# Will this change to a Trainium2 kernel pass its check?

The kernel runs 3 model parts in a row (w2v, aftf, olmo1) on the 8 cores of one Trainium2 chip. It is written with Tile and Bass and kept as a source tree under src/, which a build step joins into one file. The check builds it, runs it in the instruction-level simulator with the race detector on, and compares the outputs with a reference. The source before the change passes.

## The change

~~~diff
--- a/src/common/arena.py
+++ b/src/common/arena.py
@@ -17,7 +17,7 @@
         check(plan)
         base = nc.lookup_mloc(slab).addr
         self.t = {n: nc.alloc_sbuf_tensor_at(n, list(s), t, offset=base + o) for n, (o, s, t, _, _) in plan.items()}
-        for name, shape in (("y0_root", [1280, 1024]), ("y1_root", [512, 1024]), ("y2_root0", [256, 1024]), ("y2_root1", [256, 1024])):
+        for name, shape in (("y0_root", [1280, 1024]), ("y1_root0", [256, 1024]), ("y1_root1", [256, 1024]), ("y2_root0", [256, 1024]), ("y2_root1", [256, 1024])):
             self.t[name] = nc.dram_tensor(name, shape, BF16)
         self.pair = [nc.alloc_psum_tensor(f"pair{i}", [128, 2, 512], F32) for i in range(PAIRS)]
     def __getitem__(self, name):
--- a/src/schedule.py
+++ b/src/schedule.py
@@ -89,7 +89,7 @@
         mlp.run(K, B, (3,), (0, 1))
         fold = olmo1_fold.Fold(K, 1)
         olmo1_fold.steps(K, fold, 8)
-    with exchange.round_of(K, 6, "p2_0_d0", "p2_0_d1", "z3_d", "pB_d0", "pB_d1", "y0_root"):
+    with exchange.round_of(K, 7, "p2_0_d0", "p2_0_d1", "z3_d", "pB_d0", "pB_d1", "y0_root", "y1_root0"):
         mlp.run(K, C, range(4), range(4), loads=olmo1_load.gate_up(K, "gate10", "gate11"))
         scatter(K, "p2_0_d0", "p2_0_s0")
         mlp.run(K, C, downs=range(4, 8))
@@ -97,6 +97,7 @@
         mlp.run(K, B, downs=(2, 3, 4), beside=fold, every=2)
         finish.run(K, C, ("stg2", 2))
         stores.send_stripes(K, a["y0_root"], w2v.A.stripes, a["yA"])
+        stores.send_rows(K, a["y1_root0"], a["y2"][0:32, :])
         olmo1_enter.run(K, a["y2"])
         mlp.run(K, B, downs=(5, 6))
         olmo1_enter.columns(K)
@@ -109,13 +110,13 @@
         z3()
         scatter(K, "pB_d0", "pB_s0")
         scatter(K, "pB_d1", "pB_s1")
-    names = ("p2_1_d0", "p2_1_d1", "p3_d0", "p3_d1", "y0_root", "y1_root", "y2_root0", "y2_root1")
+    names = ("p2_1_d0", "p2_1_d1", "p3_d0", "p3_d1", "y0_root", "y1_root1", "y2_root0", "y2_root1")
     with exchange.round_of(K, 8, *names):
         gateup.quarter(K, 0, olmo1_load.down(K, "dn00", "dn01"))
         for q in range(1, 4):
             gateup.quarter(K, q)
         load_(K, "olmo1_3", olmo1_load.down(K, "dn10", "dn11"))
-        stores.store(K, *stores.stripe_moves(K, a["y0_root"], w2v.A.stripes))
+        stores.store(K, *stores.stripe_moves(K, a["y0_root"], w2v.A.stripes), (K.outs[1][0:256, :], a["y1_root0"][:, :]))
         mlp.run(K, D, downs=range(8))
         scatter(K, "p2_1_d0", "p2_1_s0")
         scatter(K, "p2_1_d1", "p2_1_s1")
@@ -129,10 +130,11 @@
         down.total(K, 0)
         stores.send_rows(K, a["y2_root0"], a["y3"][:, 0:1024])
         finish.run(K, D)
-        stores.send_stripes(K, a["y1_root"], ((0, 1), (256, 1)), a["y2"])
+        stores.send_rows(K, a["y1_root1"], a["y2"][32:64, :])
         down.total(K, 1)
         stores.send_rows(K, a["y2_root1"], a["y3"][:, 1024:2048])
-    stores.store(K, (K.outs[2][:, 0:1024], a["y2_root0"][:, :]), *((K.outs[1][:, c : c + 512], a["y1_root"][:, c : c + 512]) for c in (0, 512)))
+    stores.store(K, (K.outs[2][:, 0:1024], a["y2_root0"][:, :]))
+    stores.store(K, (K.outs[1][256:512, :], a["y1_root1"][:, :]))
     stores.store(K, (K.outs[2][:, 1024:2048], a["y2_root1"][:, :]))
 def gather(K, dst, src, later=False):
     return exchange.gather(K, K.A[dst][:, :, :], K.A[src][:, :, :], later)
~~~

## Review

The diff replaces y1_root by y1_root0 and y1_root1, raises the round of 6 transfers that fills y0_root to 7 (round 6 below; the round of 8 transfers is round 8) and moves half of the y2 rows earlier. What stands before and after those hunks in src/schedule.py, and which step writes y2 ahead of the new send?

~~~text
$ cat -n src/schedule.py | sed -n '66,145p'
66	        aftf_load.cast(K)
67	    with exchange.round_of(K, 5, "x1_d", "hB_d", "mix2_d", "h2_d0", "h2_d1"):
68	        finish.run(K, A, ("stg2", 0))
69	        enter.run(K, a["yA"])
70	        project.matmuls(K, B)
71	        project.columns(K, aftf_groups.ENTER)
72	        x1 = gather(K, "x1_d", "x1_s", later=True)
73	        project.norm(K, B)
74	        project.columns(K, B)
75	        x1()
76	        gather(K, "hB_d", "hB_s")
77	        near.flip(K)
78	        olmo1_fold.steps(K, fold)
79	        warm.run(K, 12)
80	        mix.run(K, aftf_load.late(K) + olmo1_load.gate_up(K, "up11"))
81	        scatter(K, "mix2_d", "mix2_s")
82	        mlp.run(K, B, (0, 1))
83	        project.matmuls(K, P, olmo1_load.gate_up(K, "up10"))
84	        project.norm(K, P)
85	        mlp.run(K, B, (2,))
86	        for p in (C, D):
87	            project.columns(K, p)
88	            gather(K, p.hd, p.h)
89	        mlp.run(K, B, (3,), (0, 1))
90	        fold = olmo1_fold.Fold(K, 1)
91	        olmo1_fold.steps(K, fold, 8)
92	    with exchange.round_of(K, 6, "p2_0_d0", "p2_0_d1", "z3_d", "pB_d0", "pB_d1", "y0_root"):
93	        mlp.run(K, C, range(4), range(4), loads=olmo1_load.gate_up(K, "gate10", "gate11"))
94	        scatter(K, "p2_0_d0", "p2_0_s0")
95	        mlp.run(K, C, downs=range(4, 8))
96	        scatter(K, "p2_0_d1", "p2_0_s1")
97	        mlp.run(K, B, downs=(2, 3, 4), beside=fold, every=2)
98	        finish.run(K, C, ("stg2", 2))
99	        stores.send_stripes(K, a["y0_root"], w2v.A.stripes, a["yA"])
100	        olmo1_enter.run(K, a["y2"])
101	        mlp.run(K, B, downs=(5, 6))
102	        olmo1_enter.columns(K)
103	        z3 = gather(K, "z3_d", "z3_s", later=True)
104	        mlp.run(K, B, downs=(7,))
105	        mlp.run(K, D, range(4))
106	        down.residual(K)
107	        olmo1_fold.steps(K, fold)
108	        warm.run(K, 20)
109	        z3()
110	        scatter(K, "pB_d0", "pB_s0")
111	        scatter(K, "pB_d1", "pB_s1")
112	    names = ("p2_1_d0", "p2_1_d1", "p3_d0", "p3_d1", "y0_root", "y1_root", "y2_root0", "y2_root1")
113	    with exchange.round_of(K, 8, *names):
114	        gateup.quarter(K, 0, olmo1_load.down(K, "dn00", "dn01"))
115	        for q in range(1, 4):
116	            gateup.quarter(K, q)
117	        load_(K, "olmo1_3", olmo1_load.down(K, "dn10", "dn11"))
118	        stores.store(K, *stores.stripe_moves(K, a["y0_root"], w2v.A.stripes))
119	        mlp.run(K, D, downs=range(8))
120	        scatter(K, "p2_1_d0", "p2_1_s0")
121	        scatter(K, "p2_1_d1", "p2_1_s1")
122	        finish.run(K, B)
123	        stores.send_stripes(K, a["y0_root"], w2v.B.stripes, a["yB"])
124	        for c in range(4):
125	            down.part(K, c)
126	            if c % 2:
127	                scatter(K, f"p3_d{c // 2}", f"p3_s{c // 2}")
128	        stores.store(K, *stores.stripe_moves(K, a["y0_root"], w2v.B.stripes))
129	        down.total(K, 0)
130	        stores.send_rows(K, a["y2_root0"], a["y3"][:, 0:1024])
131	        finish.run(K, D)
132	        stores.send_stripes(K, a["y1_root"], ((0, 1), (256, 1)), a["y2"])
133	        down.total(K, 1)
134	        stores.send_rows(K, a["y2_root1"], a["y3"][:, 1024:2048])
135	    stores.store(K, (K.outs[2][:, 0:1024], a["y2_root0"][:, :]), *((K.outs[1][:, c : c + 512], a["y1_root"][:, c : c + 512]) for c in (0, 512)))
136	    stores.store(K, (K.outs[2][:, 1024:2048], a["y2_root1"][:, :]))
137	def gather(K, dst, src, later=False):
138	    return exchange.gather(K, K.A[dst][:, :, :], K.A[src][:, :, :], later)
139	def scatter(K, dst, src, later=False):
140	    return exchange.scatter(K, K.A[dst][:, :, :], K.A[src][:, :, :], later)
~~~

Lines 92 to 99 show finish.run(K, C) before the stripe send of yA; which code writes y2 was not shown. Hazards so far: y2 rows sent before they are written, y2 bytes reused, round counts, queue order. Where are round_of, send_rows and the y2 and y1_root tiles defined and used across src/?

~~~text
$ grep -rnE 'def (round_of|send_rows|send_stripes|store|stripe_moves|gather|scatter)\b|y1_root|y2_root|"y2"|"y3"|"yB"|\.y2\b' src
src/olmo1/down.py:23:            step = nc.tensor.transpose(ps[:, 32 * n : 32 * n + 32], a["y2"][0:32, 128 * n : 128 * n + 128], a["ident"][0:32, 0:32])
src/olmo1/down.py:26:        s.last(s.pe, a["y2"], a["ident"])
src/olmo1/down.py:30:    parts, res, yT, y, ident = a[f"p3_d{h}"], a["y1T"], a[f"y3T{h}"], a["y3"], a["ident"]
src/olmo1/plan.py:20:    "y3": (121 * KB, (32, 2048), BF16, 17, 17),
src/schedule.py:100:        olmo1_enter.run(K, a["y2"])
src/schedule.py:112:    names = ("p2_1_d0", "p2_1_d1", "p3_d0", "p3_d1", "y0_root", "y1_root", "y2_root0", "y2_root1")
src/schedule.py:123:        stores.send_stripes(K, a["y0_root"], w2v.B.stripes, a["yB"])
src/schedule.py:130:        stores.send_rows(K, a["y2_root0"], a["y3"][:, 0:1024])
src/schedule.py:132:        stores.send_stripes(K, a["y1_root"], ((0, 1), (256, 1)), a["y2"])
src/schedule.py:134:        stores.send_rows(K, a["y2_root1"], a["y3"][:, 1024:2048])
src/schedule.py:135:    stores.store(K, (K.outs[2][:, 0:1024], a["y2_root0"][:, :]), *((K.outs[1][:, c : c + 512], a["y1_root"][:, c : c + 512]) for c in (0, 512)))
src/schedule.py:136:    stores.store(K, (K.outs[2][:, 1024:2048], a["y2_root1"][:, :]))
src/schedule.py:137:def gather(K, dst, src, later=False):
src/schedule.py:139:def scatter(K, dst, src, later=False):
src/common/arena.py:20:        for name, shape in (("y0_root", [1280, 1024]), ("y1_root", [512, 1024]), ("y2_root0", [256, 1024]), ("y2_root1", [256, 1024])):
src/common/exchange.py:7:def round_of(K, transfers, *filled):
src/common/exchange.py:21:def gather(K, dst, src, later=False):
src/common/exchange.py:24:def scatter(K, dst, src, later=False):
src/common/stores.py:3:def send_stripes(K, dst, stripes, src):
src/common/stores.py:7:def send_rows(K, dst, src):
src/common/stores.py:9:def store(K, *moves):
src/common/stores.py:13:def stripe_moves(K, src, stripes):
src/aftf/groups.py:8:        wdn="wdn2", ps=f"p2_{h}_s", pd=f"p2_{h}_d", x="xC", y="y2",
src/aftf/plan.py:29:    "y2": (42 * KB, (64, 1024), BF16, 15, 17),
src/w2v/plan.py:44:    "yB": (195 * KB, (96, 1024), BF16, 13, 14),
~~~

The grep put round_of at src/common/exchange.py:7 and placed y2 in src/aftf/plan.py:29 at 42 KB, shape (64, 1024), steps 15 to 17. How does round_of count transfers, and what do filled names, gather and scatter wait on?

~~~text
$ cat -n src/common/exchange.py | sed -n '1,75p'
1	from contextlib import contextmanager
2	from concourse import mybir
3	from concourse.replica_groups import get_cc_xor_peer_info
4	from src.common.section import whole
5	from src.common.types import CORES, GROUPS
6	@contextmanager
7	def round_of(K, transfers, *filled):
8	    outs = [whole(K.A[n]) for n in filled]
9	    with K.tc.collective(replica_groups=GROUPS, shared_outs=outs, sems=transfers) as cc:
10	        K.round = (cc, iter(cc.sems))
11	        yield
12	        assert next(K.round[1], None) is None, "the round has transfers left"
13	def send(K, dst, src, later, **how):
14	    cc, sems = K.round
15	    arrived = next(sems)
16	    with K.nc.named_scope("send_" + src.tensor.name):
17	        inc = cc.remote_dma_broadcast_einops(dst, src, remote_sem=arrived, **how)
18	        if later:
19	            return lambda: cc.wait_inc(arrived, inc, acquire=[dst], block_collective=True)
20	        cc.wait_inc(arrived, inc, acquire=[dst])
21	def gather(K, dst, src, later=False):
22	    flat = src if len(src.shape) == 2 else src.rearrange("p k t -> p (k t)")
23	    return send(K, dst, flat, later, repeat="R p c -> S p R c")
24	def scatter(K, dst, src, later=False):
25	    return send(K, dst, src, later, rearrange="R p S c -> S p R c")
26	def to_root(K, dst, parts):
27	    cc, sems = K.round
28	    arrived = next(sems)
29	    for place, src in parts(0):
30	        K.nc.sync.dma_start(out=place, in_=src)
31	    for arm in K.tc.SwitchCoreId([mybir.EngineType.Pool], n=128):
32	        rank = arm.logical % CORES
33	        if rank:
34	            peer = get_cc_xor_peer_info(arm.logical, rank)
35	            for place, src in parts(rank):
36	                cc.remote_dma(place, src, remote_sem=arrived, pid=peer.peer_pid, routing_id=peer.peer_routing_id, dma_engine_mask=peer.peer_dma_mask)
37	        else:
38	            masks = [get_cc_xor_peer_info(arm.logical + r, r).peer_dma_mask for r in range(1, CORES)]
39	            cc.wait_entry_barrier(synchronizes=[whole(dst)])
40	            cc.wait_inc(arrived, len(parts(0)) * sum(m.bit_count() for m in masks), acquire=[whole(dst)])
~~~

The grep put send_rows at src/common/stores.py:7 beside send_stripes at line 3 and store at line 9. On which queue do these run, what regions do they write on the root core, and what do they wait on?

~~~text
$ cat -n src/common/stores.py | sed -n '1,40p'
1	from src.common import exchange
2	from src.w2v.config import rows
3	def send_stripes(K, dst, stripes, src):
4	    def parts(rank):
5	        return [(rows(dst, first, step, 32 * rank, 32), src[32 * h : 32 * h + 32, :]) for h, (first, step) in enumerate(stripes)]
6	    exchange.to_root(K, dst, parts)
7	def send_rows(K, dst, src):
8	    exchange.to_root(K, dst, lambda rank: [(dst[32 * rank : 32 * rank + 32, :], src)])
9	def store(K, *moves):
10	    with K.tc.If(K.rank == 0):
11	        for dst, src in moves:
12	            K.nc.sync.dma_start(out=dst, in_=src)
13	def stripe_moves(K, src, stripes):
14	    return [(rows(K.outs[0], first, step, 0, 256), rows(src, first, step, 0, 256)) for first, step in stripes]
~~~

The lines show one semaphore per transfer, wait_entry_barrier and wait_inc called in the root's arm of a Pool switch, and row 32*rank in both send forms; the sync queue carries the root's own copy. Lines 91 and 107 of schedule.py leave fold work around the new send. On which engines and tiles does src/olmo1/fold.py work?

~~~text
$ cat -n src/olmo1/fold.py | sed -n '1,50p'
1	from src.common.section import section
2	from src.common.types import ALU
3	class Fold:
4	    def __init__(self, K, c):
5	        self.K, self.c, self.i, self.scaled, self.added = K, c, 0, [], []
6	        self.todo = [(w, k) for w in ("up", "gate") for k in range(8)]
7	    def into(self, s, _):
8	        self.s = s
9	    def step(self):
10	        if self.i < len(self.todo):
11	            self.scaled.append(self.scale(*self.todo[self.i]))
12	        if 0 < self.i <= len(self.todo):
13	            self.add(*self.todo[self.i - 1])
14	        self.i += 1
15	    def scale(self, w, k):
16	        s, a, nc = self.s, self.K.A, self.K.nc
17	        high, g, t = a[f"{w}{self.c}1"], a["vec3"], a[f"ft{self.c}{self.i % 3}"]
18	        s.last(s.dve, high, g, t)
19	        s.dve.wait(*self.added[-2:-1])
20	        return s.dve.tick(nc.vector.tensor_scalar(out=t[:, :], in0=high[:, k, :], scalar1=g[:, 8 + k : 9 + k], scalar2=None, op0=ALU.mult))
21	    def add(self, w, k):
22	        s, a, nc = self.s, self.K.A, self.K.nc
23	        low, g, t = a[f"{w}{self.c}0"], a["vec3"], a[f"ft{self.c}{(self.i - 1) % 3}"]
24	        s.dve.wait(self.scaled[self.i - 1])
25	        s.last(s.dve, low, g, t)
26	        self.added.append(s.dve.tick(nc.vector.scalar_tensor_tensor(out=low[:, k, :], in0=low[:, k, :], scalar=g[:, k : k + 1], in1=t[:, :], op0=ALU.mult, op1=ALU.add)))
27	def steps(K, fold, n=None):
28	    left = len(fold.todo) + 1 - fold.i
29	    n = left if n is None else min(n, left)
30	    if not n:
31	        return
32	    with section(K, f"fold{fold.c}{fold.i}") as s:
33	        fold.into(s, None)
34	        for _ in range(n):
35	            fold.step()
~~~

The first grep gave y2 in src/aftf/plan.py:29 at 42 KB and y3 in src/olmo1/plan.py:20, with two step numbers each. Which tiles of src/olmo1/plan.py lie at 42 KB and up, and at which steps do they begin and end?

~~~text
$ cat -n src/olmo1/plan.py | sed -n '1,45p'
1	from src.common.types import BF16, F32
2	KB = 1024
3	AT = {"gate00": 0, "gate01": 8, "up00": 46, "up01": 54, "gate10": 16, "gate11": 54, "up10": 8, "up11": 54}
4	SPAN = {"gate00": (2, 15), "up00": (2, 15), "gate01": (2, 8), "up01": (2, 8), "gate10": (11, 16), "up10": (9, 16), "gate11": (13, 15), "up11": (9, 12)}
5	DOWN = {"dn00": (70, 13), "dn01": (78, 13), "dn10": (165, 16), "dn11": (26, 16)}
6	PLAN = {
7	    **{n: (o * KB, (128, 8, 512), BF16, *SPAN[n]) for n, o in AT.items()},
8	    **{n: (o * KB, (128, 2, 2048), BF16, since, 17) for n, (o, since) in DOWN.items()},
9	    **{f"ft0{i}": ((16 + i) * KB, (128, 512), BF16, 6, 8) for i in range(3)},
10	    **{f"ft1{i}": ((102 + i) * KB, (128, 512), BF16, 9, 15) for i in range(3)},
11	    "z3_s": (67 * KB, (128, 8, 32), BF16, 15, 16),
12	    "z3_d": (135 * KB, (128, 8, 256), BF16, 11, 16),
13	    **{f"hid3_s{q}": ((62 + q) * KB, (128, 2, 256), BF16, 16, 17) for q in range(4)},
14	    "sg0": (193 * KB, (128, 256), F32, 16, 16),
15	    "sg1": (194 * KB, (128, 256), F32, 16, 16),
16	    "y1T": (66 * KB, (128, 256), BF16, 15, 17),
17	    **{f"p3_s{h}": ((102, 114)[h] * KB, (128, 8, 256), BF16, 17, 17) for h in range(2)},
18	    **{f"p3_d{h}": ((127 + 4 * h) * KB, (128, 8, 256), BF16, 16, 17) for h in range(2)},
19	    **{f"y3T{h}": ((67 * KB + 512, 66 * KB + 512)[h], (128, 256), BF16, 17, 17) for h in range(2)},
20	    "y3": (121 * KB, (32, 2048), BF16, 17, 17),
21	    "vec3": (197 * KB + 320, (128, 16), F32, 0, 15),
22	    "vec3_b": (197 * KB + 384, (128, 16), BF16, 0, 5),
23	}
~~~

src/olmo1/fold.py:14-26 puts fold on DVE with s.last and ticks kept across sections; src/olmo1/plan.py:3-20 puts none of its tiles at 42 to 44 KB. Still open: the writer of y2, other tiles there, and section bookkeeping. Where are p.y, finish and section defined, and which plans name offsets from 40 to 44 KB?

~~~text
$ grep -rnE 'p\.y\b|import .*finish|import .*olmo1_enter|as olmo1_enter|class Section|def (section|whole|last|tick|wait|check)\b|\(4[0-4] \* KB|gpsimd|nc\.sync|\bdef run\(K, p' src
src/olmo1/load.py:5:    K.nc.gpsimd.tensor_copy(K.A["vec3"][:, :], K.A["vec3_b"][:, :])
src/schedule.py:5:from src.common import arena, consts, exchange, finish, mlp, project, stores, warm
src/schedule.py:8:from src.olmo1 import enter as olmo1_enter
src/common/section.py:2:ENGINES = ("tensor", "scalar", "vector", "gpsimd")
src/common/section.py:3:def whole(t):
src/common/section.py:8:    def tick(self, step):
src/common/section.py:12:    def wait(self, *marks):
src/common/section.py:17:class Section:
src/common/section.py:20:        self.sp = Clock(self, nc.sync, None)
src/common/section.py:25:    def last(self, clock, *tensors):
src/common/section.py:35:def section(K, name):
src/common/arena.py:9:def check(plan):
src/common/stream.py:13:                K.nc.sync.wait_ge(sem, n)
src/common/stream.py:15:            K.nc.sync.dma_start(out=dst, in_=src, allow_slow_non_contiguous=bool(slow)).then_inc(sem, 16)
src/common/mlp.py:47:def run(K, p, ups=(), downs=(), beside=None, loads=(), every=1):
src/common/project.py:28:        s.pool.tick(nc.gpsimd.tensor_tensor(out=x[:, :], in0=x[:, :], in1=a[p.after][0:T, :], op=ALU.add))
src/common/consts.py:11:    K.nc.gpsimd.memset(K.A["power"][:, :], -0.5)
src/common/consts.py:14:    nc.gpsimd.memset(f[:, :], 0.0)
src/common/consts.py:15:    nc.gpsimd.affine_select(out=f[:, :], in_=f[:, :], pattern=[[-1, 128]], compare_op=ALU.not_equal, fill=1.0, base=0, channel_multiplier=1)
src/common/consts.py:16:    nc.gpsimd.tensor_copy(b[:, :], f[:, :])
src/common/consts.py:17:    nc.gpsimd.memset(K.A["ones"][:, :], 1.0)
src/common/finish.py:3:def run(K, p, stats=None):
src/common/finish.py:5:    x, y, rows = a[p.x], a[p.y], slice(p.at, p.at + T)
src/common/finish.py:6:    with section(K, f"finish_{p.y}{p.at}") as s:
src/common/exchange.py:30:        K.nc.sync.dma_start(out=place, in_=src)
src/common/context.py:19:        self.rank = self.nc.sync.partition_id()
src/common/norms.py:11:    s.pool.wait(s.pool.tick(nc.gpsimd.tensor_scalar(out=v, in0=v, scalar1=float(eps), scalar2=None, op0=ALU.add)))
src/common/norms.py:12:    return s.pool.tick(nc.gpsimd.tensor_tensor(out=v, in0=v, in1=power, op=ALU.pow))
src/common/norms.py:15:    return s.pool.tick(nc.gpsimd.tensor_scalar(out=sc[:, 14:15], in0=sc[:, 0:1], scalar1=sc[:, 1:2], scalar2=-1.0, op0=ALU.mult, op1=ALU.mult))
src/common/stores.py:12:            K.nc.sync.dma_start(out=dst, in_=src)
src/aftf/near.py:15:            s.pool.tick(nc.gpsimd.affine_select(out=diag, in_=diag, pattern=[[-1, 128]], compare_op=ALU.is_ge, fill=0.0, base=0, channel_multiplier=1))
src/aftf/plan.py:4:    "pos": (42 * KB, (128, 4, 512), BF16, 0, 9),
src/aftf/plan.py:29:    "y2": (42 * KB, (64, 1024), BF16, 15, 17),
src/aftf/enter.py:12:        s.pool.tick(nc.gpsimd.tensor_tensor(out=a["xC"][:, :], in0=x[:, :], in1=a["bo2"][:, :], op=ALU.add))
src/aftf/load.py:13:    K.nc.gpsimd.tensor_copy(K.A["vec2"][:, 0:39], K.A["vec2_b"][:, 0:39])
src/w2v/load.py:33:    K.nc.gpsimd.tensor_copy(K.A["vec1"][:, c0:c1], K.A["vec1_b"][:, c0:c1])
~~~

The grep shows y2 at src/aftf/plan.py:29, pos at 42 KB ended at step 9, finish at src/common/finish.py:3-6 writing rows p.at on, and Section at src/common/section.py:17; other tiles near 42 KB stay unlisted. Which tensors does Section declare to Tile?

~~~text
$ cat -n src/common/section.py | sed -n '1,60p'
1	from contextlib import contextmanager
2	ENGINES = ("tensor", "scalar", "vector", "gpsimd")
3	def whole(t):
4	    return t[tuple(slice(None) for _ in t.shape)]
5	class Clock:
6	    def __init__(self, section, engine, sem):
7	        self.section, self.engine, self.sem, self.n, self.seen = section, engine, sem, 0, {}
8	    def tick(self, step):
9	        step.then_inc(self.sem, 1)
10	        self.n += 1
11	        return self, self.n
12	    def wait(self, *marks):
13	        for clock, n in marks:
14	            if clock.section is self.section and self.seen.get(clock, 0) < n:
15	                self.seen[clock] = n
16	                self.engine.wait_ge(clock.sem, n)
17	class Section:
18	    def __init__(self, nc, sems, done):
19	        self.done, self.at_end, self.loads = done, {}, {}
20	        self.sp = Clock(self, nc.sync, None)
21	        self.clocks = [Clock(self, getattr(nc, e), sem) for e, sem in zip(ENGINES, sems)]
22	        self.pe, self.act, self.dve, self.pool = self.clocks
23	    def free(self, mark, *tensors):
24	        self.done.setdefault((mark[0].sem, mark[1]), []).extend(map(whole, tensors))
25	    def last(self, clock, *tensors):
26	        for t in tensors:
27	            self.at_end[clock, t.name] = t
28	    def close(self):
29	        for (clock, _), t in self.at_end.items():
30	            self.free((clock, clock.n), t)
31	        for c in self.clocks:
32	            if c.n:
33	                self.done.setdefault((c.sem, c.n), [])
34	@contextmanager
35	def section(K, name):
36	    done = {}
37	    with K.nc.named_scope(name), K.tc.tile_critical(name=name, done=done):
38	        s = Section(K.nc, K.sems, done)
39	        yield s
40	        s.close()
~~~

Section bookkeeping stands in src/common/section.py; finish from src/common/finish.py:3 is the writer whose rows the earlier send reads. Which engine writes y2 rows there, does C stay within rows 0 to 31, and does later D work rewrite them?

~~~text
$ cat -n src/common/finish.py | sed -n '1,45p'
1	from src.common.section import section
2	from src.common.types import ALU
3	def run(K, p, stats=None):
4	    nc, a, T = K.nc, K.A, p.T
5	    x, y, rows = a[p.x], a[p.y], slice(p.at, p.at + T)
6	    with section(K, f"finish_{p.y}{p.at}") as s:
7	        for half in range(2):
8	            ps, cols = a.bank(2 * half), slice(512 * half, 512 * half + 512)
9	            pd = a[f"{p.pd}{half}"]
10	            for j in range(4):
11	                for r in range(8):
12	                    mm = nc.tensor.matmul(ps[rows, 128 * j : 128 * j + 128], lhsT=pd[:, r, T * j : T * j + T], rhs=a["ident"][:, :], start=r == 0, stop=r == 7)
13	            s.dve.wait(s.pe.tick(mm))
14	            done = s.dve.tick(nc.vector.tensor_tensor(out=y[rows, cols], in0=x[rows, cols], in1=ps[rows, :], op=ALU.add))
15	            if stats:
16	                s.dve.wait(done)
17	                s.dve.tick(nc.vector.bn_stats(out=a[stats[0]][rows, stats[1], 2 + 6 * half : 8 + 6 * half], in_=y[rows, cols]))
18	                s.last(s.dve, a[stats[0]])
19	            s.last(s.pe, pd, a["ident"])
20	        s.last(s.dve, x, y, a.pair[0], a.pair[1])
~~~

src/common/finish.py:5-14 writes y2 on DVE in rows p.at to p.at+T and declares y2 at line 20, so a D write stays outside C rows; C's p.at was not shown. Open: seven semaphores, acquisition, contiguous DMA. Which library lines allot collective semaphores, and order shared_outs and acquire?

~~~text
$ grep -rnE 'def collective\b|shared_outs|def wait_entry_barrier|def wait_inc|block_collective|65535|MAX_.*(SEM|ELEM|DESC)' lib/concourse
(library or docs, not printed)
~~~

The grep did not print the allotment or acquire code; z3 is gathered after the new send. Which rows does group C own, by the fields near src/aftf/groups.py:8 that finish.py:5 slices?

~~~text
$ cat -n src/aftf/groups.py | sed -n '1,30p'
1	from types import SimpleNamespace
2	from src.aftf.config import BA, BM, BUP, EPS, GA, GM, MINE
3	ENTER = SimpleNamespace(T=MINE, at=0, z="zg2", h="x1_s", vec="vec2", gain=GA, bias=BA, banks=(4, 5))
4	PROJECT = SimpleNamespace(T=MINE, mix="mix2_d", w="wo2", x="xC", z="zg2", scratch="stg2", row=1, eps=EPS, after="bd2")
5	def stripe(h):
6	    return SimpleNamespace(
7	        T=32, at=32 * h, z="zg2", h=f"h2_s{h}", vec="vec2", gain=GM, bias=BM, banks=((4, 5), (0, 2))[h], hd=f"h2_d{h}", wup="wup2", hid=f"hid2_{h}", bup=BUP,
8	        wdn="wdn2", ps=f"p2_{h}_s", pd=f"p2_{h}_d", x="xC", y="y2",
9	    )
10	STRIPES = (stripe(0), stripe(1))
~~~

src/aftf/groups.py:7-10 gives h 0 rows 0 to 31 with p2_0 and h 1 rows 32 to 63 with p2_1, matching both new sends. Next on y2 stands olmo1_enter, imported at schedule.py:8. Does it write y2 in place, and which engines would it hold behind the root's Pool wait?

~~~text
$ cat -n src/olmo1/enter.py | sed -n '1,45p'
1	from src.common import norms
2	from src.common.section import section
3	from src.olmo1.config import EPS
4	def run(K, y):
5	    nc, a = K.nc, K.A
6	    sc, z, x = a["stg2"][0:32, 2, :], a["zg2"], y[0:32, :]
7	    with section(K, "enter_olmo1") as s:
8	        ready = norms.mean_var(s, nc, sc)
9	        s.dve.wait(norms.rstd(s, nc, sc, EPS, a["power"][0:32, 0:1], ready))
10	        s.dve.tick(norms.normalize(nc, z[0:32, :], x, sc))
11	        s.last(s.dve, y, z, a["stg2"])
12	        s.last(s.pool, a["power"])
13	def columns(K):
14	    nc, a = K.nc, K.A
15	    z, z3 = a["zg2"], a["z3_s"]
16	    x = z[0:32, :].rearrange("p (f k) -> p f k", k=8)
17	    with section(K, "columns_olmo1") as s:
18	        for half, clock in enumerate((s.dve, s.act)):
19	            ps = a.half(4 + half)
20	            for k in range(4):
21	                step = nc.tensor.transpose(ps[:, 32 * k : 32 * k + 32], x[:, :, 4 * half + k], a["ident"][0:32, 0:32])
22	            clock.wait(s.pe.tick(step))
23	            copy = (nc.vector.tensor_copy, nc.scalar.copy)[half]
24	            step = copy(z3[:, 4 * half : 4 * half + 4, :], ps[:, 0:128].rearrange("p (k t) -> p k t", k=4))
25	            s.free(clock.tick(step), z3, a.pair[2])
26	        s.last(s.pe, z, a["ident"])
~~~

src/olmo1/enter.py:6-10 passes zg2 rows and y2 rows 0 to 31 to norms.normalize; its body was not shown, so the output being zg2 is likely. Line 9 runs norms.rstd, which norms.py:11-12 places on Pool, traced after the send. Semaphore allotment, acquire and large contiguous stores remain open. Does the changed kernel pass?

## Verdict

1. The change splits y1_root into two DRAM tensors, sends y2 rows 0 to 31 in round 6 and the rest in round 8, and stores row halves.
2. Contents: groups.py:7-10 ties h 0 to rows 0-31 and p2_0, h 1 to rows 32-63 and p2_1. finish.py:5-14 writes those rows on DVE, before each send (schedule.py:98, 131). send_rows writes at 32*rank, as stripes (0, 1) and (256, 1) did, so the output rows match. enter.py:10 likely writes zg2, leaving y2 intact.
3. Overwrite: the D write uses rows 32-63, disjoint from the early send. y2 stays planned for steps 15 to 17 (aftf/plan.py:29); no olmo1/plan.py tile lies at 42 to 44 KB. Other plans were not fully listed, but the read only moves earlier.
4. Counts: round 6 has seven transfers; exchange.py:15 takes one semaphore for each scatter or gather and line 28 one for each send to the root, and line 40 scales the announced count by len(parts(0)), one for each send of y2 rows. The library's allotment is unread: open.
5. Order: the send is traced before enter's Pool work and after both p2_0 scatters on every core, so no cycle shows. z3 opens later; fold.py:18-26 computes on DVE.
6. For reading y1_root0 in round 8, exchange.py:40 names it in acquire for the peers' rows, and the sync copy at line 30 is left to Tile's tracking. This weighs most; it is likely ordered but open in the library, as is the large contiguous store. Likely passes.

Forecast: passes.

## The check

~~~text
tile_stack_w2v_aftf_olmo1.py: 37 modules, 1237 lines
Relative error of output 0 in the simulator: 3.564e-03
Relative error of output 1 in the simulator: 4.761e-03
Relative error of output 2 in the simulator: 5.818e-03
1 passed
~~~

## What the pass rests on

The check passed, so the order between peers' arrivals and the round 8 store of y1_root0 held; the run does not show why. The acquire at src/common/exchange.py:40 is the candidate. Which lines of the library's tile.py define wait_inc, acquire and shared_outs?

~~~text
$ grep -rnE 'acquire|shared_outs|def wait_inc|def collective|def wait_entry_barrier|synchronizes' lib/concourse/tile.py
(library or docs, not printed)
~~~

The grep pointed to lib/concourse/tile.py:727 for wait_inc, with acquire described around 739 to 755, and line 1200 for the entry barrier. What exactly does acquire make later readers wait for?

~~~text
$ cat -n lib/concourse/tile.py | sed -n '727,806p'
(library or docs, not printed)
~~~

The grep also pointed to the block's text at lib/concourse/tile.py:629 to 692. Does leaving a collective block, or its shared_outs list, make later reads wait on arrivals even without acquire?

~~~text
$ cat -n lib/concourse/tile.py | sed -n '610,689p'
(library or docs, not printed)
~~~

By lib/concourse/tile.py:739 to 742, when a peer-written buffer stands in acquire, reads and writes of it that this core makes later are held until the arrivals. By 627 to 630 the token alone says nothing of data readiness; 611 to 616 name slots whose announced arrivals a ready signal waits for. Does that signal touch shared_outs, so that the y0_root reader is ordered behind it?

~~~text
$ grep -rnE 'shared_outs|_outs\b.*(release|synchron)|release=.*|barrier_sem\.(signal|wait)|ready signal' lib/concourse/tile.py
(library or docs, not printed)
~~~

The grep answered in part: lib/concourse/tile.py:2422 to 2500 builds the ready signal with a release list drawn from shared_ins and shared_outs. Does that release also hold this core's later reads, such as the y0_root store ahead of the y1_root0 store?

~~~text
$ cat -n lib/concourse/tile.py | sed -n '2412,2491p'
(library or docs, not printed)
~~~

lib/concourse/tile.py:2429 and 2480 to 2489 give the first ready signal shared_ins and shared_outs as its release, unless it is the signal between HBM siblings, and a list of slots to wait for; whether later reads of y0_root wait for that signal was not shown. Does the store of y1_root0 race with the peers' writes when the acquire names y1_root1 instead?

The acquire at src/common/exchange.py:40 makes later accesses of y1_root0 wait for the seven peers' rows; the store at src/schedule.py:119 of the changed file, issued on sync by src/common/stores.py:12, reads them. With the same count announced for y1_root1 instead, that store keeps its order behind the core's own copy at exchange.py:30 but loses the declared wait for the peers' writes at line 36. The race detector should report a RaceCondition on y1_root0, unless the y0_root stores ahead on sync already follow the round 8 ready signal.

~~~diff
--- a/src/common/exchange.py
+++ b/src/common/exchange.py
@@ -37,5 +37,6 @@
         else:
             masks = [get_cc_xor_peer_info(arm.logical + r, r).peer_dma_mask for r in range(1, CORES)]
             cc.wait_entry_barrier(synchronizes=[whole(dst)])
-            cc.wait_inc(arrived, len(parts(0)) * sum(m.bit_count() for m in masks), acquire=[whole(dst)])
+            held = whole(K.A["y1_root1"]) if whole(dst).tensor.name == "y1_root0" else whole(dst)
+            cc.wait_inc(arrived, len(parts(0)) * sum(m.bit_count() for m in masks), acquire=[held])
 
~~~

The build should succeed. In the run the race detector likely stops the root core with a RaceCondition on y1_root0, between a peer's remote write from exchange.py:36 and the root's store read at stores.py:12.

~~~text
tile_stack_w2v_aftf_olmo1.py: 37 modules, 1238 lines
Relative error of output 0 in the simulator: 3.564e-03
Relative error of output 1 in the simulator: 4.761e-03
Relative error of output 2 in the simulator: 5.818e-03
1 passed
~~~

The check passed under this patch, so no run shows that the store rests on the acquire of y1_root0; another order, likely the round 8 ready signal's wait, may cover that store. Whether the patch's test of the tensor's name matched was not shown. The remaining choice is the send's place behind finish of C at schedule.py:98. Does the early send fail when it precedes that write?

The change sends y2 rows 0 to 31 early, so it rests on the program order of src/schedule.py: finish.run(K, C) writes these rows on DVE (src/common/finish.py:14) before send_rows reads them. With the send traced ahead of finish, its read stands before that write. The own copy at src/common/exchange.py:30 and the remote sends at line 36 should then read bytes at 42 KB that were not written through y2, such as those of an earlier tile there.

~~~diff
--- a/src/schedule.py
+++ b/src/schedule.py
@@ -95,9 +95,9 @@
         mlp.run(K, C, downs=range(4, 8))
         scatter(K, "p2_0_d1", "p2_0_s1")
         mlp.run(K, B, downs=(2, 3, 4), beside=fold, every=2)
-        finish.run(K, C, ("stg2", 2))
         stores.send_stripes(K, a["y0_root"], w2v.A.stripes, a["yA"])
         stores.send_rows(K, a["y1_root0"], a["y2"][0:32, :])
+        finish.run(K, C, ("stg2", 2))
         olmo1_enter.run(K, a["y2"])
         mlp.run(K, B, downs=(5, 6))
         olmo1_enter.columns(K)
~~~

The build likely succeeds and the simulator stops with a bad read of y2 rows 0 to 31, reported as uninitialized or potentially conflicting, at exchange.py:30 or 36. If that check lets it through, output 1 has wrong values.

~~~text
tile_stack_w2v_aftf_olmo1.py: 37 modules, 1237 lines
E   concourse.bass_interp.WorkerFailure: Worker process crashed during simulation: 1 (exit code 1), 2 (exit code 1), 3 (exit code 1), 4 (exit code 1), 5 (exit code 1), 6 (exit code 1), 7 (exit code 1), 8 (exit code 1)
E   Worker 1 raised RuntimeError: Attempt to read data for sbuf tensor timed_kernel/y2_193 (id: 106) accessed memory that's potentially conflicting with
E     - timed_kernel/pos_159 (debug: Some(OpDebugInfo(OpDebugInfoData { op_name: None, tensorizer_id: None, filename: Some("tile_stack_w2v_aftf_olmo1.py"), lineno: Some(395), bass_funcname: Some("common_arena__Arena.__init__"), kernel_name: Some("test_tile_stack_w2v_aftf_olmo1:timed_kernel"), 
E    [len(self.mem_ids) = 149]
E   caused by RuntimeError: in instruction I-2476: OpDebugInfo(OpDebugInfoData { op_name: None, tensorizer_id: None, filename: Some("tile_stack_w2v_aftf_olmo1.py"), lineno: Some(453), bass_funcname: Some("common_exchange__to_root"), kernel_name: Some("test_tile_stack_w2v_aftf_olmo1:timed_kernel"), 
E   (The other workers' errors are in this exception's `raised`, and on stderr.)
1 failed
~~~

## Why

In src/schedule.py, finish.run(K, C) stands before the new send of y2 rows 0 to 31. src/common/finish.py:14 writes those rows on DVE, and src/aftf/groups.py:7 gives stripe 0 the 32 rows from 0. With the send traced ahead of finish, the run failed: a read of y2 in to_root met memory potentially conflicting with pos, which src/aftf/plan.py:4 also places at 42 KB.

The first try slipped in its forecast of a RaceCondition on y1_root0: under that patch the check still passed. Nothing printed shows that the patch's name test matched, so the runs do not isolate what orders the peers' rows before that store.

In these runs, the check passed where each send of y2 rows was traced behind the finish that writes them, and failed where one was traced ahead of it.

Read before the verdict: src/schedule.py:66-145, src/common/exchange.py:1-75, src/common/stores.py:1-40, src/olmo1/fold.py:1-50, src/olmo1/plan.py:1-45, src/common/section.py:1-60, src/common/finish.py:1-45, src/aftf/groups.py:1-30, src/olmo1/enter.py:1-45.
